# Will this change to a Trainium2 kernel pass its check?

The kernel runs 3 model parts in a row (falcon, hunyuan, whisper) on the 8 cores of one Trainium2 chip. It is written with Tile and Bass and kept as a source tree under src/, which a build step joins into one file. The check builds it, runs it in the instruction-level simulator with the race detector on, and compares the outputs with a reference. The source before the change passes.

## The change

~~~diff
--- a/src/common/handover.py
+++ b/src/common/handover.py
@@ -25,7 +25,7 @@
             n = min(width, self.cols - c0)
             if n > 0:
                 src = rows[64 * h:64 * h + SHARE * n_tiles, :n]
-                tokens_to_all(self.batch, self.x[c][:, :, c0:c0 + n], src)
+                tokens_to_all(self.batch, self.x[c][:, :, c0:c0 + n], src, counted=True)
                 self.sent.append(slice(c0, c0 + n))
                 self.layer.nc.vector.tensor_copy(self.own[at:at + SHARE * n_tiles, c0:c0 + n], src)
     def finish(self, c):
--- a/src/common/memory_map.py
+++ b/src/common/memory_map.py
@@ -71,7 +71,7 @@
     "hunyuan": {
         "cond": (5,), "mod01": (6,), "heads": (7,), "mod2": (7,), "warm": (7,),
         "ln": (0, 1, 2), "qk": (3, 4), "v": (5, 6), "turn": (7,),
-        "early_max": ((0, 1, 2), (3, 4, 5)), "late_max": ((0, 1, 2), (0, 1, 5)), "max": (0, 1), "scores": (2, 4), "row": (7,), "pv": (6,),
+        "early_max": ((4, 6, 7), (0, 1, 2)), "late_max": ((3, 5, 4), (0, 1, 5)), "max": (0, 1), "scores": (2, 4), "row": (7,), "pv": (6,),
         "text": (0, 1), "text_kv": (4, 5), "late_vectors": (6,), "residual": (1, 2), "mix": (3,), "text_gain": (6,), "o": (0, 1, 2),
         "cq": (0, 1), "rms": (2,), "cross": (3, 4, 7, 3, 0, 1, 4, 7), "turn_p": (5,), "cross_pv": (6,), "mix2": (2,),
         "co": (0, 1, 7), "mod345": (3,), "mean": (3,), "gate": (5, 6, 5), "var": (4,), "bias_up": (7,),
--- a/src/common/norms.py
+++ b/src/common/norms.py
@@ -29,14 +29,14 @@
     for bank, on_act, ks in groups:
         for i, k in enumerate(ks):
             scale_shift(L.nc, out(k), bank[:, i, :], scale(k), shift(k), on_act)
-def rms_heads(L, z, out, squares, sums, engine=None, meanwhile=None):
+def head_roots(L, z, squares, sums):
     nc, (rows, heads, width) = L.nc, z.shape
     sums = sums.next()[0:rows, 0:heads]
     for i in range(heads):
         nc.scalar.activation(squares.next()[0:rows, :], z[:, i, :], ACT.Square, accum_out=sums[:, i:i + 1])
     rsqrt(nc, sums, sums, L.eps, 1.0 / width)
-    if meanwhile is not None:
-        meanwhile()
-    (engine or nc.gpsimd).tensor_tensor(out, z, repeated(sums, width), ALU.mult)
+    return sums
+def scale_heads(engine, out, z, roots):
+    engine.tensor_tensor(out, z, repeated(roots, z.shape[2]), ALU.mult)
     return out
 
--- a/src/common/ownership.py
+++ b/src/common/ownership.py
@@ -8,6 +8,6 @@
     send(L, out, in_, alone, rearrange="R (S j) t f -> S (t j) R f", sizes={"j": SHARE, "t": in_.shape[1]})
 def tokens_to_columns(L, out, in_):
     send(L, out, in_, rearrange="R (t j) (S n) -> S (R j) t n", sizes={"j": SHARE, "n": out.shape[2]})
-def tokens_to_all(batch, out, in_):
-    batch.send(out, in_, repeat="R (t a) f -> S (R a) t f", sizes={"t": out.shape[1]})
+def tokens_to_all(batch, out, in_, counted=False):
+    batch.send(out, in_, counted, repeat="R (t a) f -> S (R a) t f", sizes={"t": out.shape[1]})
 
--- a/src/falcon/mlp.py
+++ b/src/falcon/mlp.py
@@ -100,16 +100,15 @@
     end = len(blocks) - 1
     batch_ends = (2, end) if last else (end,)
     L.hand_over.reserve(c, len(batch_ends))
-    L.exchange.open([b.parts for b in blocks] + [b.rows for b in blocks], 2 * len(blocks), counted=True)
+    L.exchange.open([b.parts for b in blocks] + [b.rows for b in blocks], len(blocks) + len(store_after), counted=True)
     def pass_on(n):
-        rows, cols = blocks[n].rows, blocks[n].cols
-        slot = lambda r: rows[:, r, cols]
-        L.hand_over.send(c, slot(0), blocks[n].lo, blocks[n].width)
+        L.hand_over.send(c, blocks[n].rows[:, 0, blocks[n].cols], blocks[n].lo, blocks[n].width)
         if n in batch_ends:
             L.hand_over.finish(c)
-        stored = store_after.get(n)
-        store = (lambda: store_rows(L, stored[0], c, stored[1])) if stored else None
-        to_rank_0(L, slot, slot(0), [rows[:, 1:, cols]], store, in_place=True)
+    def collect(n):
+        rows, lo = store_after[n]
+        slot = lambda r: rows[:, r, :]
+        to_rank_0(L, slot, slot(0), [rows[:, 1:, :]], lambda: store_rows(L, rows, c, lo), in_place=True)
     def compute(n):
         send_partials(L, blocks[n], down_block(L, blocks[n]))
     def finish(n, on_pe=False):
@@ -118,8 +117,9 @@
         guest, enter = L.fill.emit, L.arena.enter
         run_steps(
             (compute, 0), (guest,), (compute, 1), (guest,), (finish, 0), (pass_on, 0), (compute, 2), (guest,), (finish, 1),
-            (compute, 3), (pass_on, 1), (guest,), (compute, 4), (enter, "f_end"),
+            (pass_on, 1), (compute, 3), (guest,), (compute, 4), (enter, "f_end"),
             (guest,), (finish, 2, True), (pass_on, 2), (guest,), (finish, 3, True), (pass_on, 3), (finish, 4, True), (pass_on, 4),
+            (collect, 1), (collect, 2), (collect, 4),
         )
         L.fill.drain()
     else:
@@ -128,6 +128,9 @@
             finish(n)
             if n:
                 pass_on(n - 1)
+            if n - 1 in store_after:
+                collect(n - 1)
         pass_on(end)
+        collect(end)
     L.exchange.close()
 
--- a/src/hunyuan/cross.py
+++ b/src/hunyuan/cross.py
@@ -2,7 +2,7 @@
 from src.common.elementwise import add, mul, repeated
 from src.common.exchange import send
 from src.common.matmul import accumulate, contract, turn, turn_blocks
-from src.common.norms import rms_heads, rsqrt
+from src.common.norms import head_roots, rsqrt, scale_heads
 from src.common.ordering import scoped
 from src.common.softmax import divide_by_sum, negated_max
 from src.common.types import ACT, BF16, F32
@@ -23,7 +23,8 @@
     contract(nc, bank[:], [(L.memT[:, k, 128 * i:128 * i + 128], L.wckv[:, :, k, :]) for k in range(8)])
     add(nc, z[:], bank[:].rearrange("p a (h e) -> p (a h) e", e=E), L.bckv[:].rearrange("p (a e) -> p a e", e=E))
     nc.gpsimd.tensor_copy(L.vc[:, i, :, 0:E], z[:, 2:4, :])
-    L.kn[i] = rms_heads(L, z[:, 0:2, :], L.zn.next()[:, 0:2, :], L.squares, L.square_sums)
+    roots = head_roots(L, z[:, 0:2, :], L.squares, L.square_sums)
+    L.kn[i] = scale_heads(nc.gpsimd, L.zn.next()[:, 0:2, :], z[:, 0:2, :], roots)
 @scoped
 def text_gain(L):
     nc = L.nc
--- a/src/hunyuan/layer.py
+++ b/src/hunyuan/layer.py
@@ -27,7 +27,7 @@
     L.m01, L.part01, L.mod01 = L.keep("m01", [128, 8, 22]), L.keep("part01", [128, 22]), L.keep("mod01", [128, 22])
     L.m2, L.part2 = L.keep("m2", [128, 8, 11]), L.keep("part2", [128, 11])
     L.exchange.reserve([L.m01])
-    first_section(L)
+    first_section(L, behind=x.tile(0)[:, 0:1])
     alloc_qkv_phase(L)
     alloc_heads(L)
     for unit in (begin_mod01, mod01, first_rows, finish_mod01, first_tiles, more_tiles):
@@ -75,10 +75,10 @@
     nc.gpsimd.memset(L.vc[:, :, :, E:E + 1], 1.0)
     nc.gpsimd.memset(L.kc[64:128, :, :], 0.0)
     run_steps(
-        (qkv_norm, L, 0), (qkv_matmul, L, 1), (qk_turn, L, 0), (qkv_norm, L, 1), (qkv_matmul, L, 2), (ln_moments, L, 1, 0, 3),
-        (qk_turn, L, 1), (qkv_norm, L, 2), (qkv_matmul, L, 3), (qk_turn, L, 2), (ln_moments, L, 1, 3), (ln_roots, L, 1),
-        (ln_apply, L, 4), (ln_apply, L, 5), (qkv_norm, L, 3), (mod2, L), (turn_tiles, L, 4, 5), (qkv_matmul, L, 4), (qk_turn, L, 3),
-        (qkv_norm, L, 4), (qkv_matmul, L, 5), (qkv_norm, L, 5), (early_max, L, 1), (qk_turn, L, 4), (qk_turn, L, 5),
+        (qkv_norm, L, 0), (qkv_matmul, L, 1), (qkv_norm, L, 1), (qk_turn, L, 0), (qkv_matmul, L, 2), (qkv_norm, L, 2), (qk_turn, L, 1),
+        (ln_moments, L, 1, 0, 3), (qkv_matmul, L, 3), (qkv_norm, L, 3), (qk_turn, L, 2), (ln_moments, L, 1, 3), (ln_roots, L, 1),
+        (qk_turn, L, 3), (ln_apply, L, 4), (ln_apply, L, 5), (turn_tiles, L, 4, 5), (mod2, L), (early_max, L, 0), (qkv_matmul, L, 4),
+        (qkv_norm, L, 4), (qkv_matmul, L, 5), (qkv_norm, L, 5), (qk_turn, L, 4), (early_max, L, 1), (qk_turn, L, 5),
     )
     self_attention(L, lambda: keep_warm(L, 3, "pv"), lambda: text_turn(L))
 def output(L):
--- a/src/hunyuan/plan.py
+++ b/src/hunyuan/plan.py
@@ -48,13 +48,13 @@
 def head_vectors(L):
     L.head_rows = Rows(L.heads, L.keep("head_rows", [20, E], BF16), tuple(HEAD_COLUMNS), E)
     return [L.head_rows.load(L.ins)]
-def first_section(L):
+def first_section(L, behind):
     L.wm01, m01 = w_mod(L, 0, 2 * D, "w_mod01", pieces=2)
     L.wm2, m2 = w_mod(L, 2 * D, D, "w_mod2")
     w_q, w_k, w_v = w_qkv(L)
     L.stream.section("hunyuan_first", [
-        cond_row(L), [w_q, w_v], m01, [*mod01_bias(L), *head_vectors(L)], m2, [w_k, *qkv_bias(L)],
-    ])
+        cond_row(L), m01, [w_q, w_v], [*mod01_bias(L), *head_vectors(L)], m2, [w_k, *qkv_bias(L)],
+    ], behind=behind)
 def text_section(L):
     L.stream.section("hunyuan_text", [text(L), late_vectors(L)])
 def load_o(L):
--- a/src/hunyuan/qkv.py
+++ b/src/hunyuan/qkv.py
@@ -1,17 +1,16 @@
 from src.common.arena import BankRing, Ring, Shelf
 from src.common.elementwise import add
 from src.common.matmul import accumulate, contract, turn_blocks
-from src.common.norms import normalise, rms_heads, rsqrt, scale_groups, turn_groups
+from src.common.norms import head_roots, normalise, rsqrt, scale_groups, scale_heads, turn_groups
 from src.common.ordering import scoped
 from src.common.types import ACT, BF16, F32, P
-from src.hunyuan.attn import early_max
 from src.hunyuan.config import D, E, KT, NT, SL, T
 GROUPS = (
     (range(0, 4), [(D // 4 * i, D // 4 * (i + 1)) for i in range(4)]),
     (range(4, 6), [(0, 512), (1024, D), (512, 768), (768, 1024)]),
 )
 def alloc_qkv_phase(L):
-    L.xn, L.acc, L.qn = {}, {}, {}
+    L.xn, L.acc, L.qk_z, L.qk_roots = {}, {}, {}, {}
     L.ln_stats = [L.keep("ln_stats", [P, len(tts), 27]) for tts, _ in GROUPS]
     L.st = {tt: stats[:, i, :] for stats, (tts, _) in zip(L.ln_stats, GROUPS) for i, tt in enumerate(tts)}
     L.xh = Ring(L, "xh", [P, D], BF16, 4)
@@ -68,16 +67,17 @@
         contract(nc, v[:], [(h, L.wqkv[2][:, k, :])], opens=k == 0, closes=k == KT - 1)
 @scoped
 def qkv_norm(L, tt):
-    nc, (qk, v), z = L.nc, L.acc[tt], L.z.next()
+    nc, (qk, v) = L.nc, L.acc[tt]
+    z = L.qk_z[tt] = L.z.next()
     by_head = lambda ap: ap.rearrange("p (a e) -> p a e", e=E)
     add(nc, z[:], qk[:].rearrange("p a (h e) -> p (a h) e", e=E), by_head(L.bqkv[:, 0:2 * SL]))
     add(nc, L.V[:, tt, :, 0:E], by_head(v[:]), by_head(L.bqkv[:, 2 * SL:3 * SL]))
-    last = {"engine": nc.vector, "meanwhile": lambda: early_max(L, 0)} if tt == NT - 1 else {}
-    L.qn[tt] = rms_heads(L, z[:], L.zn.next()[:], L.squares, L.square_sums, **last)
+    L.qk_roots[tt] = head_roots(L, z[:], L.squares, L.square_sums)
 @scoped
 def qk_turn(L, tt):
-    nc, bank = L.nc, L.turn_banks.next()
-    turn_blocks(L, bank[0:E], [L.qn[tt][:, i, :] for i in range(4)])
+    nc, bank, zn = L.nc, L.turn_banks.next(), L.zn.next()
+    scale_heads(nc.vector, zn[:], L.qk_z[tt][:], L.qk_roots[tt])
+    turn_blocks(L, bank[0:E], [zn[:, i, :] for i in range(4)])
     cols = slice(P * tt, P * tt + P)
     nc.scalar.copy(L.qT[0:E, :, cols], bank[0:E, 0:2, :])
     nc.scalar.activation(L.kT[0:E, :, cols], bank[0:E, 2:4, :], ACT.Copy, scale=L.gk[:, 0:1])
~~~

## Review

The diff changes the banks of early_max and late_max in memory_map.py and moves early_max calls in layer.py. Where are early_max, late_max, head_roots' old form rms_heads, zn, L.z and square_sums defined and used over the whole of src?

~~~text
$ grep -rnE 'early_max|late_max|rms_heads|\.zn\b|L\.z\b|"zn"|"z"|square_sums|L\.qn\b|turn_banks' src
src/hunyuan/cross.py:5:from src.common.norms import rms_heads, rsqrt
src/hunyuan/cross.py:22:    nc, bank, z = L.nc, L.bank("text_kv", [128, 2, SL], F32, i), L.z.next()
src/hunyuan/cross.py:26:    L.kn[i] = rms_heads(L, z[:, 0:2, :], L.zn.next()[:, 0:2, :], L.squares, L.square_sums)
src/hunyuan/layer.py:9:from src.hunyuan.attn import alloc_attention, early_max, self_attention
src/hunyuan/layer.py:81:        (qkv_norm, L, 4), (qkv_matmul, L, 5), (qkv_norm, L, 5), (early_max, L, 1), (qk_turn, L, 4), (qk_turn, L, 5),
src/hunyuan/attn.py:53:def early_max(L, n):
src/hunyuan/attn.py:55:        maxima(L, n, 0, i, L.bank("early_max", [P, NB], F32, (n, i)))
src/hunyuan/attn.py:70:            maxima(L, n, 1, i, L.bank("late_max", [P, NB], F32, (n, i)))
src/hunyuan/qkv.py:4:from src.common.norms import normalise, rms_heads, rsqrt, scale_groups, turn_groups
src/hunyuan/qkv.py:7:from src.hunyuan.attn import early_max
src/hunyuan/qkv.py:14:    L.xn, L.acc, L.qn = {}, {}, {}
src/hunyuan/qkv.py:18:    L.z = Ring(L, "z", [P, 4, E], F32, 3)
src/hunyuan/qkv.py:19:    L.zn = Ring(L, "zn", [P, 4, E], BF16, 4)
src/hunyuan/qkv.py:21:    L.square_sums = L.kept.ring("square_sums", [P, 4], F32, 4)
src/hunyuan/qkv.py:25:    L.turn_banks = BankRing(L, "turn", [P, 4, P], BF16)
src/hunyuan/qkv.py:71:    nc, (qk, v), z = L.nc, L.acc[tt], L.z.next()
src/hunyuan/qkv.py:75:    last = {"engine": nc.vector, "meanwhile": lambda: early_max(L, 0)} if tt == NT - 1 else {}
src/hunyuan/qkv.py:76:    L.qn[tt] = rms_heads(L, z[:], L.zn.next()[:], L.squares, L.square_sums, **last)
src/hunyuan/qkv.py:79:    nc, bank = L.nc, L.turn_banks.next()
src/hunyuan/qkv.py:80:    turn_blocks(L, bank[0:E], [L.qn[tt][:, i, :] for i in range(4)])
src/common/memory_map.py:37:    "zn": (36, 2.75, "f_end", "h_out"), "z": (43.5, 4.125, "f_end", "h_out"), "text": (127.25, 13.5, "h_qkv", "h_out"),
src/common/memory_map.py:74:        "early_max": ((0, 1, 2), (3, 4, 5)), "late_max": ((0, 1, 2), (0, 1, 5)), "max": (0, 1), "scores": (2, 4), "row": (7,), "pv": (6,),
src/common/norms.py:32:def rms_heads(L, z, out, squares, sums, engine=None, meanwhile=None):
~~~

The grep placed them: early_max and late_max in attn.py lines 53-70, the z, zn, square_sums and turn rings in qkv.py lines 18-25. Which key and query columns does maxima read for each n and part, and does early_max for n 0 need columns that qk_turn has not yet written at its new place in layer.py?

~~~text
$ cat -n src/hunyuan/attn.py | sed -n '1,80p'
1	from src.common.arena import BankRing, Ring
2	from src.common.matmul import contract
3	from src.common.ordering import run_steps, scoped
4	from src.common.ownership import heads_to_tokens
5	from src.common.softmax import divide_by_sum, negated_max
6	from src.common.types import ACT, ALU, BF16, F32, NB, P
7	from src.hunyuan.config import E, NT, SL, T
8	Q = T // 2
9	class Unit:
10	    def __init__(self, L, half, head, mix):
11	        self.half, self.head, self.mix, self.neg = half, head, mix, L.neg.next()
12	def alloc_attention(L):
13	    L.max_banks = BankRing(L, "max", [P, NB], F32)
14	    L.score_banks = BankRing(L, "scores", [P, 2, NB], F32)
15	    L.pt = Ring(L, "pt", [P, NT, Q], BF16, 3)
16	    L.mix = Ring(L, "mix", [P, 3, SL], BF16, 2)
17	    L.neg = L.kept.ring("neg", [P, 3, 2], F32, 4)
18	    L.neg_bf = L.kept.ring("neg_bf", [P, 3], BF16, 4)
19	    L.rec = L.kept.ring("rec", [P, 3], F32, 2)
20	    mixes = [L.mix.next() for _ in range(2)]
21	    L.units = [Unit(L, half, head, mixes[half]) for half in range(2) for head in range(2)]
22	def maxima(L, n, part, i, bank=None):
23	    u, cut = L.units[n], 512 if n < 2 else 384
24	    keys = slice(cut, T) if part else slice(0, cut)
25	    bank = bank or L.max_banks.next()
26	    scores = bank[:, 0:keys.stop - keys.start]
27	    q0 = Q * u.half + P * i
28	    contract(L.nc, scores, [(L.qT[:, u.head, q0:q0 + P], L.kT[:, u.head, keys])])
29	    negated_max(L.nc, u.neg[:, i, part:part + 1], scores)
30	def max_row(L, n):
31	    nc, u, row, neg = L.nc, L.units[n], L.bank("row", [P, Q], F32), L.neg_bf.next()
32	    nc.vector.tensor_tensor(neg[:], u.neg[:, :, 0], u.neg[:, :, 1], ALU.min)
33	    for i in range(3):
34	        contract(nc, row[96:97, P * i:P * i + P], [(neg[:, i:i + 1], L.ident[:])])
35	    nc.scalar.copy(L.qT[96:97, u.head, Q * u.half:Q * u.half + Q], row[96:97, :])
36	def exp_scores(L, n, k):
37	    u, bank = L.units[n], L.score_banks.next()
38	    if k == 0:
39	        u.pt = L.pt.next()
40	    for j in range(2):
41	        keys = slice(P * (2 * k + j), P * (2 * k + j) + P)
42	        contract(L.nc, bank[:, j, 0:Q], [(L.kT[:, u.head, keys], L.qT[:, u.head, Q * u.half:Q * u.half + Q])])
43	    L.nc.scalar.activation(u.pt[:, 2 * k:2 * k + 2, :], bank[:, :, 0:Q], ACT.Exp)
44	def weigh_values(L, n, i):
45	    u = L.units[n]
46	    if i == 0:
47	        u.pv = L.bank("pv", [P, 3, E + 1], F32)
48	    contract(L.nc, u.pv[:, i, :], [(u.pt[:, k, P * i:P * i + P], L.V[:, k, u.head, :]) for k in range(NT)])
49	    if i == 2:
50	        cols = slice(E * u.head, E * u.head + E)
51	        divide_by_sum(L.nc, u.mix[:, :, cols], u.pv[:, :, 0:E], u.pv[:, :, E], L.rec.next()[:])
52	@scoped
53	def early_max(L, n):
54	    for i in range(3):
55	        maxima(L, n, 0, i, L.bank("early_max", [P, NB], F32, (n, i)))
56	@scoped
57	def self_attention(L, second, last):
58	    def E_(n, k):
59	        exp_scores(L, n, k)
60	    def V(n, i):
61	        weigh_values(L, n, i)
62	    def M(n, part, i):
63	        maxima(L, n, part, i)
64	    def R(n):
65	        max_row(L, n)
66	    def X(half):
67	        heads_to_tokens(L, L.mixg[half][:], L.units[2 * half].mix[:], alone=half == 1)
68	    for n in range(2):
69	        for i in range(3):
70	            maxima(L, n, 1, i, L.bank("late_max", [P, NB], F32, (n, i)))
71	        if n == 0:
72	            second()
73	            R(0)
74	    run_steps(
75	        (E_, 0, 0), (R, 1), (M, 2, 0, 0), (E_, 0, 1), (M, 2, 1, 0), (M, 2, 0, 1), (E_, 0, 2), (M, 2, 1, 1), (M, 2, 0, 2),
76	        (E_, 1, 0), (M, 2, 1, 2), (V, 0, 0), (R, 2), (M, 3, 0, 0), (E_, 1, 1), (V, 0, 1), (M, 3, 1, 0), (M, 3, 0, 1),
77	        (E_, 1, 2), (M, 3, 1, 1), (V, 0, 2), (M, 3, 0, 2), (E_, 2, 0), (M, 3, 1, 2), (V, 1, 0), (R, 3),
78	        (E_, 2, 1), (V, 1, 1), (E_, 2, 2), (V, 1, 2), (X, 0),
79	        (E_, 3, 0), (V, 2, 0), (E_, 3, 1), (V, 2, 1), (E_, 3, 2), (last,), (V, 2, 2), (V, 3, 0), (V, 3, 1), (V, 3, 2), (X, 1),
80	    )
~~~

The grep in src showed z as a ring of 3, zn as a ring of 4 and square_sums as a kept ring of 4 in qkv.py. How deep are the rings against the number of tiles that stay open between qkv_norm and qk_turn?

~~~text
$ cat -n src/hunyuan/qkv.py | sed -n '1,80p'
1	from src.common.arena import BankRing, Ring, Shelf
2	from src.common.elementwise import add
3	from src.common.matmul import accumulate, contract, turn_blocks
4	from src.common.norms import normalise, rms_heads, rsqrt, scale_groups, turn_groups
5	from src.common.ordering import scoped
6	from src.common.types import ACT, BF16, F32, P
7	from src.hunyuan.attn import early_max
8	from src.hunyuan.config import D, E, KT, NT, SL, T
9	GROUPS = (
10	    (range(0, 4), [(D // 4 * i, D // 4 * (i + 1)) for i in range(4)]),
11	    (range(4, 6), [(0, 512), (1024, D), (512, 768), (768, 1024)]),
12	)
13	def alloc_qkv_phase(L):
14	    L.xn, L.acc, L.qn = {}, {}, {}
15	    L.ln_stats = [L.keep("ln_stats", [P, len(tts), 27]) for tts, _ in GROUPS]
16	    L.st = {tt: stats[:, i, :] for stats, (tts, _) in zip(L.ln_stats, GROUPS) for i, tt in enumerate(tts)}
17	    L.xh = Ring(L, "xh", [P, D], BF16, 4)
18	    L.z = Ring(L, "z", [P, 4, E], F32, 3)
19	    L.zn = Ring(L, "zn", [P, 4, E], BF16, 4)
20	    L.squares = L.kept.ring("squares", [P, E], BF16, 2)
21	    L.square_sums = L.kept.ring("square_sums", [P, 4], F32, 4)
22	    L.ln_banks = BankRing(L, "ln", [P, 1024], BF16)
23	    L.qk_banks = BankRing(L, "qk", [P, 2, SL], F32)
24	    L.v_banks = BankRing(L, "v", [P, SL], F32)
25	    L.turn_banks = BankRing(L, "turn", [P, 4, P], BF16)
26	def alloc_heads(L):
27	    nc, heads = L.nc, Shelf(L, "heads")
28	    L.qT, L.kT = heads.tile("qT", [P, 2, T], BF16), heads.tile("kT", [P, 2, T], BF16)
29	    L.V = heads.tile("V", [P, NT, 2, E + 1], BF16)
30	    nc.gpsimd.memset(L.qT[64:128, :, :], 0.0)
31	    nc.gpsimd.memset(L.kT[64:128, :, :], 0.0)
32	    nc.gpsimd.memset(L.kT[96:97, :, :], 1.0)
33	    nc.gpsimd.memset(L.V[:, :, :, E:E + 1], 1.0)
34	@scoped
35	def ln_moments(L, group, first=0, last=4):
36	    tts, parts = GROUPS[group]
37	    for i in range(first, last):
38	        for tt in tts:
39	            L.nc.vector.bn_stats(L.st[tt][:, 6 * i:6 * i + 6], L.x.tile(tt)[:, slice(*parts[i])])
40	    if last == len(parts):
41	        for tt in tts:
42	            L.nc.vector.bn_aggr(L.st[tt][:, 24:26], L.st[tt][:, 0:24])
43	@scoped
44	def ln_roots(L, group):
45	    stats = L.ln_stats[group]
46	    rsqrt(L.nc, stats[:, :, 26], stats[:, :, 25], L.eps)
47	@scoped
48	def ln_apply(L, tt):
49	    st = L.st[tt]
50	    L.xn[tt] = L.xh.next()
51	    normalise(L.nc, L.xn[tt][:], L.x.tile(tt), st[:, 24:25], st[:, 26:27])
52	@scoped
53	def turn_tiles(L, *tts):
54	    width = P * len(tts)
55	    view = lambda bank: bank[:, 0:4 * width].rearrange("p (k c) -> p k c", c=width)
56	    groups = [(view(L.ln_banks.next()), act, range(k, min(k + 4, KT))) for k, act in ((0, False), (4, True), (8, False))]
57	    turn_groups(L, groups, lambda k: [L.xn[tt][:, k::KT] for tt in tts])
58	    cols = slice(P * tts[0], P * tts[0] + width)
59	    scale, shift = (lambda k: L.mod01[:, KT + k:KT + k + 1]), (lambda k: L.mod01[:, k:k + 1])
60	    scale_groups(L, groups, lambda k: L.hT[:, k, cols], scale, shift)
61	@scoped
62	def qkv_matmul(L, tt):
63	    nc = L.nc
64	    qk, v = L.acc[tt] = L.qk_banks.next(), L.v_banks.next()
65	    for k in range(KT):
66	        h = L.hT[:, k, P * tt:P * tt + P]
67	        accumulate(nc, [(qk[:, i, :], h, L.wqkv[i][:, k, :], i == 0 and k == 0, k == KT - 1) for i in range(2)])
68	        contract(nc, v[:], [(h, L.wqkv[2][:, k, :])], opens=k == 0, closes=k == KT - 1)
69	@scoped
70	def qkv_norm(L, tt):
71	    nc, (qk, v), z = L.nc, L.acc[tt], L.z.next()
72	    by_head = lambda ap: ap.rearrange("p (a e) -> p a e", e=E)
73	    add(nc, z[:], qk[:].rearrange("p a (h e) -> p (a h) e", e=E), by_head(L.bqkv[:, 0:2 * SL]))
74	    add(nc, L.V[:, tt, :, 0:E], by_head(v[:]), by_head(L.bqkv[:, 2 * SL:3 * SL]))
75	    last = {"engine": nc.vector, "meanwhile": lambda: early_max(L, 0)} if tt == NT - 1 else {}
76	    L.qn[tt] = rms_heads(L, z[:], L.zn.next()[:], L.squares, L.square_sums, **last)
77	@scoped
78	def qk_turn(L, tt):
79	    nc, bank = L.nc, L.turn_banks.next()
80	    turn_blocks(L, bank[0:E], [L.qn[tt][:, i, :] for i in range(4)])
~~~

With cut 512 and q0 from 0 to 256 for units 0 and 1, early_max reads columns 0 to 511, tiles 0 to 3, so qk_turn 3 suffices; z has 3 slots. Following the changed file memory_map.py, where do z, zn, the stream weights and the banks sit, and which tiles overlap them and until when?

~~~text
$ cat -n src/common/memory_map.py | sed -n '1,80p'
1	from src.common.types import KB
2	SBUF_BYTES = 207 * KB + 512
3	PHASES = (
4	    "f_ln", "f_att0", "f_att1", "f_up0", "f_down0", "f_up1", "f_down1", "f_end",
5	    "h_qkv", "h_att", "h_out", "h_cq", "h_co", "h_norm", "h_up", "h_down",
6	    "w_self", "w_cross", "w_mlp",
7	)
8	class Region:
9	    def __init__(self, lo, size, first, last):
10	        self.lo, self.size, self.used = int(lo), int(size), 0
11	        self.first, self.last = PHASES.index(first), PHASES.index(last)
12	def regions_of(layer, table):
13	    return {f"{layer}.{name}": Region(lo * KB, size * KB, first, last) for name, (lo, size, first, last) in table.items()}
14	FALCON = {
15	    "w_q": (0, 8, "f_ln", "f_att1"), "w_k": (8, 8, "f_ln", "f_att1"), "w_v": (16, 8, "f_ln", "f_att1"),
16	    "qk": (24, 8, "f_ln", "f_att1"), "v": (32, 4.5, "f_ln", "f_att1"), "alibi": (36.5, 16, "f_ln", "f_att1"),
17	    "w_o": (52.5, 64, "f_ln", "f_att1"),
18	    "early": (116.5, 32, "f_ln", "f_ln"),
19	    "neg": (148.5, 12, "f_ln", "f_att1"), "weights": (160.5, 6, "f_ln", "f_att1"), "wT": (166.5, 6, "f_ln", "f_att1"),
20	    "hag01": (172.5, 16, "f_ln", "f_att0"), "hag2": (188.5, 8, "f_ln", "f_att1"),
21	    "ln": (196.5, 2, "f_ln", "f_ln"), "keep": (198.5, 7.5, "f_ln", "f_end"),
22	    "x2_0": (116.5, 4, "f_att1", "f_down0"), "x2_1": (120.5, 4, "f_att1", "f_end"),
23	    "xn2": (124.5, 2, "f_att1", "f_up0"), "send2": (126.5, 4, "f_att0", "f_up0"),
24	    "b_down": (130.5, 2, "f_att1", "f_up0"), "b_o": (196.5, 2, "f_att0", "f_up0"),
25	    "w_up0": (132.5, 16, "f_att0", "f_up1"), "w_up1": (0, 16, "f_up0", "f_up1"), "w_down": (16, 32, "f_up0", "f_down1"),
26	    "h2_0": (172.5, 16, "f_att1", "f_up0"), "h2_1": (52.5, 16, "f_up0", "f_up1"),
27	    "hid_0": (188.5, 8, "f_up0", "f_down0"), "hid_1": (68.5, 8, "f_up1", "f_down1"),
28	    "stage": (76.5, 16, "f_down0", "f_end"), "parts": (94.5, 16, "f_down0", "f_end"),
29	    "rows": (148.5, 16, "f_down0", "f_end"), "sum4": (168.5, 8, "f_down0", "f_end"),
30	}
31	HUNYUAN = {
32	    "x_lo": (176.5, 11, "f_down0", "h_qkv"), "x_hi": (52.5, 5.5, "f_down1", "h_qkv"), "x_own": (124.5, 2.75, "f_down0", "h_out"),
33	    "w_q": (48, 3.78125, "f_down1", "h_qkv"), "w_k": (11, 3.78125, "f_down1", "h_qkv"), "w_v": (188.5, 3.78125, "f_down1", "h_qkv"),
34	    "w_mod01": (127.25, 11, "f_down1", "f_down1"), "w_mod2": (140.75, 5.5, "f_down1", "h_qkv"),
35	    "b_qkv": (58, 1.03125, "f_down1", "h_qkv"), "keep": (194, 4.5, "f_down1", "h_down"), "heads": (110.5, 8.09375, "f_down1", "h_att"),
36	    "xh": (0, 11, "f_down1", "h_qkv"), "hT": (16, 16.5, "f_end", "h_qkv"),
37	    "zn": (36, 2.75, "f_end", "h_out"), "z": (43.5, 4.125, "f_end", "h_out"), "text": (127.25, 13.5, "h_qkv", "h_out"),
38	    "pt": (176.5, 13.5, "h_att", "h_att"), "mix": (190, 2.0625, "h_att", "h_att"),
39	    "Kall": (94.25, 8, "h_qkv", "h_co"), "Vall": (102.25, 5.5625, "h_qkv", "h_co"), "mixg": (78.5, 5.5, "h_qkv", "h_out"),
40	    "w_o": (146.25, 30.25, "h_qkv", "h_out"), "w_cq": (0, 30.25, "h_att", "h_cq"), "w_co": (48, 30.25, "h_att", "h_co"),
41	    "keep2": (198.5, 5.125, "h_qkv", "h_down"),
42	    "mixT": (30.5, 2.0625, "h_out", "h_out"), "u": (33, 3, "h_out", "h_out"),
43	    "xpT": (113.3125, 4.125, "h_out", "h_up"), "x1T": (117.4375, 4.125, "h_out", "h_co"), "x1b": (121.5625, 2.0625, "h_out", "h_cq"),
44	    "cross": (30.5, 17.4375, "h_cq", "h_norm"), "w_mod345": (127.25, 16.5, "h_cq", "h_co"), "w_up": (146.25, 16.5, "h_cq", "h_up"),
45	    "qc": (78.5, 3, "h_cq", "h_co"), "cT": (81.5, 2.0625, "h_cq", "h_norm"), "x2rows": (83.5625, 2.75, "h_cq", "h_up"),
46	    "rall": (86.3125, 3, "h_cq", "h_up"), "x2tok": (89.3125, 2.0625, "h_cq", "h_down"), "cAll": (176.5, 16.5, "h_cq", "h_up"),
47	    "gate": (0, 5.5, "h_co", "h_norm"), "w_down": (5.5, 16.5, "h_norm", "h_down"), "hid": (22, 9, "h_up", "h_down"),
48	    "part": (31, 8.25, "h_down", "h_down"), "u3": (39.25, 4.5, "h_up", "h_up"), "xb": (45.5, 2.0625, "h_up", "h_up"),
49	    "t4": (39.25, 5.5, "h_down", "h_down"), "o": (44.75, 0.75, "h_down", "h_down"),
50	    "recv": (48, 16.5, "h_up", "h_down"), "outg": (64.5, 13.75, "h_up", "h_down"),
51	}
52	WHISPER = {
53	    "x": (162.75, 2.75, "h_up", "w_self"), "rows": (165.5, 4, "h_up", "w_mlp"),
54	    "w_k": (91.5, 6.25, "h_up", "w_self"), "w_v": (97.75, 6.25, "h_up", "w_self"), "w_q": (104, 6.25, "h_up", "w_self"),
55	    "gb_a": (110.25, 2.5, "h_up", "w_self"), "gb_cm": (142.5, 2.5, "h_up", "w_self"), "w_o": (138.75, 3.75, "h_up", "w_self"),
56	    "w_ck": (117.5, 6.25, "h_up", "w_cross"), "mem": (123.75, 15, "h_up", "w_cross"),
57	    "w_cq": (146.25, 6.25, "h_down", "w_cross"), "w_cv": (152.5, 6.25, "h_down", "w_cross"), "w_co": (158.75, 3.75, "h_down", "w_cross"),
58	    "w_up": (176.5, 12.5, "h_down", "w_mlp"), "w_down": (48, 12.5, "w_self", "w_mlp"),
59	    "memT": (0, 15, "w_self", "w_cross"), "Vaug": (15, 7.5, "w_self", "w_cross"), "KTp": (22.5, 4.5, "w_self", "w_cross"),
60	    "act_self": (78.5, 8.25, "h_down", "w_self"),
61	    "rec": (27, 15.75, "w_self", "w_mlp"), "act": (60.5, 18, "w_self", "w_mlp"), "act2": (78.5, 3.5, "w_cross", "w_mlp"),
62	    "pT": (189, 5.75, "w_cross", "w_cross"),
63	    "const": (169.5, 2.5, "h_up", "w_mlp"), "keep": (194.75, 3, "w_self", "w_mlp"),
64	}
65	PROGRAM = {"const": (206, 1.5, "f_ln", "w_mlp")}
66	REGIONS = {
67	    **regions_of("falcon", FALCON), **regions_of("hunyuan", HUNYUAN), **regions_of("whisper", WHISPER), **regions_of("program", PROGRAM),
68	}
69	PSUM = {
70	    "falcon": {"acc": (0, 1), "s": (2, 3, 4), "pt": (5, 6), "o": (7,), "mlp": (0, 2, 1, 3), "sum": (7, 6), "warm": (7,)},
71	    "hunyuan": {
72	        "cond": (5,), "mod01": (6,), "heads": (7,), "mod2": (7,), "warm": (7,),
73	        "ln": (0, 1, 2), "qk": (3, 4), "v": (5, 6), "turn": (7,),
74	        "early_max": ((0, 1, 2), (3, 4, 5)), "late_max": ((0, 1, 2), (0, 1, 5)), "max": (0, 1), "scores": (2, 4), "row": (7,), "pv": (6,),
75	        "text": (0, 1), "text_kv": (4, 5), "late_vectors": (6,), "residual": (1, 2), "mix": (3,), "text_gain": (6,), "o": (0, 1, 2),
76	        "cq": (0, 1), "rms": (2,), "cross": (3, 4, 7, 3, 0, 1, 4, 7), "turn_p": (5,), "cross_pv": (6,), "mix2": (2,),
77	        "co": (0, 1, 7), "mod345": (3,), "mean": (3,), "gate": (5, 6, 5), "var": (4,), "bias_up": (7,),
78	        "up": (0, 1, 2, 3, 4, 5), "rows": (6, 7), "down": ((0, 1, 2), (3, 4, 5)), "sum": (0,),
79	    },
80	    "whisper": {"k0": (0,), "k1": (1,), "k2": (2,), "t0": (3,), "S0": (4,), "S0a": (4,), "S0b": (5,), "S1": (6,), "S1a": (6,), "S1b": (7,)},
~~~

The qkv.py lines show z next in qkv_norm and square_sums 4 deep; the diff moves zn next from qkv_norm to qk_turn. Which code defines the arena, rings, bank allocation, stream sections, exchange and hand over, so that the release rule for a bank and the counted argument can be read?

~~~text
$ grep -rnE 'def (section|next|bank|keep|open|send|reserve|finish|close|enter|scoped|to_rank_0|run_steps|store_rows|late|tile)\b|^class |counted|behind' src/common
src/common/handover.py:4:class RowsHandOver:
src/common/handover.py:9:    def tile(self, t):
src/common/handover.py:14:    def reserve(self, c, batches=1):
src/common/handover.py:20:    def send(self, c, rows, lo, width):
src/common/handover.py:31:    def finish(self, c):
src/common/handover.py:34:class ColumnsHandOver:
src/common/handover.py:37:    def reserve(self):
src/common/handover.py:40:    def send(self, part):
src/common/arena.py:4:class Arena:
src/common/arena.py:11:    def enter(self, first, last=None):
src/common/arena.py:16:    def tile(self, name, shape, dtype, region, at=0):
src/common/arena.py:22:    def bank(self, name, shape, dtype, bank):
src/common/arena.py:25:    def close(self):
src/common/arena.py:28:class Shelf:
src/common/arena.py:36:    def tile(self, name, shape, dtype):
src/common/arena.py:40:class Ring:
src/common/arena.py:44:    def next(self):
src/common/arena.py:49:class BankRing:
src/common/arena.py:52:    def next(self):
src/common/stream.py:3:class Load:
src/common/stream.py:9:class Gate:
src/common/stream.py:14:    def open(self, engine, ap):
src/common/stream.py:16:class ActFirst:
src/common/stream.py:22:class Stream:
src/common/stream.py:30:    def section(self, name, items, after=None, behind=None):
src/common/stream.py:31:        if behind is not None:
src/common/stream.py:32:            hold_until(self.nc.sync, behind)
src/common/stream.py:49:    def plain(self, name, loads, behind=None):
src/common/stream.py:51:            if behind is not None:
src/common/stream.py:52:                hold_until(self.nc.sync, behind)
src/common/stream.py:59:    def close(self, ins):
src/common/memory_map.py:8:class Region:
src/common/constants.py:4:class Constants:
src/common/vectors.py:5:class Columns:
src/common/vectors.py:13:class Rows:
src/common/weights.py:7:class Weight:
src/common/exchange.py:4:class Exchange:
src/common/exchange.py:7:    def reserve(self, buffers, sends=1):
src/common/exchange.py:9:    def open(self, buffers, sends, counted=False):
src/common/exchange.py:15:        self.block = self.tc.collective(replica_groups=CHIP, shared_outs=shared, sems=sends + counted)
(62 lines in all)
~~~

The map put z at 43.5 and zn at 36 KB from f_end and x_lo at 176.5 from f_down0. The grep named exchange.py line 9: how does open turn sends and counted into semaphores, and what does send count?

~~~text
$ cat -n src/common/exchange.py | sed -n '1,75p'
1	from concourse import bass
2	from concourse.libnrt import TRN2_NUM_CORES_PER_NODE, PhysicalAddress, get_dma_mask_from_physical, logical_to_physical_core_id
3	from src.common.types import CHIP, ENG, N_CORES
4	class Exchange:
5	    def __init__(self, tc):
6	        self.tc, self.nc, self.block, self.cc, self.reserved = tc, tc.nc, None, None, []
7	    def reserve(self, buffers, sends=1):
8	        self.reserved.append((buffers, sends))
9	    def open(self, buffers, sends, counted=False):
10	        self.close()
11	        for more, n in self.reserved:
12	            buffers, sends = [*buffers, *more], sends + n
13	        self.reserved.clear()
14	        shared = list({b.tensor.name: b[:] for b in buffers}.values())
15	        self.block = self.tc.collective(replica_groups=CHIP, shared_outs=shared, sems=sends + counted)
16	        self.cc = self.block.__enter__()
17	        self.count_sem = self.cc.sems[-1] if counted else None
18	        self.left, self.counted, self.sources = list(self.cc.sems[:sends]), 0, []
19	    def close(self):
20	        if self.block is not None:
21	            assert not self.left, f"{len(self.left)} sends of the block were not made"
22	            if self.sources:
23	                self.cc.wait_inc(self.count_sem, self.counted, acquire_for_writing=self.sources, block_collective=True)
24	            self.block.__exit__(None, None, None)
25	            self.block = None
26	    def take_sem(self):
27	        return self.left.pop(0)
28	    def beside_signals(self, inst):
29	        for signal in self.cc.barrier_signals:
30	            self.tc.declare_no_dep(inst.ins, signal, reason="a part that this core alone writes")
31	class Batch:
32	    def __init__(self, L):
33	        self.exchange, self.sem, self.inc = L.exchange, L.exchange.take_sem(), 0
34	    def send(self, out, in_, counted=False, **pattern):
35	        x = self.exchange
36	        how = {"local_sem": x.count_sem} if counted else {}
37	        self.inc += x.cc.remote_dma_broadcast_einops(out, in_, remote_sem=self.sem, **how, **pattern)
38	        if counted:
39	            x.counted += x.nc.gpsimd.remote_dma_broadcast_local_sem_inc
40	            x.sources.append(in_)
41	    def wait(self, buffers, alone=False):
42	        self.exchange.cc.wait_inc(self.sem, self.inc, acquire=buffers, block_collective=alone)
43	def send(L, out, in_, alone=False, **pattern):
44	    batch = Batch(L)
45	    batch.send(out, in_, **pattern)
46	    batch.wait([out], alone)
47	def gather(L, out, in_):
48	    send(L, out, in_, repeat="R p f -> S p R f")
49	def scatter(L, out, in_, alone=False):
50	    send(L, out, in_, alone, rearrange="R p S f -> S p R f")
51	ARMS = 2 * TRN2_NUM_CORES_PER_NODE
52	def rank_of(arm):
53	    return arm.logical % N_CORES
54	def core_at(arm, rank):
55	    logical = (arm.logical - rank_of(arm) + rank) % TRN2_NUM_CORES_PER_NODE
56	    return PhysicalAddress.from_phys(logical_to_physical_core_id(logical, arm.node_id_4, trn_type="TRN2"))
57	def engines_to(source, target):
58	    return get_dma_mask_from_physical(source.phys, target.phys)
59	def to_rank_0(L, slot, in_, acquire, store=None, in_place=False):
60	    x, sem, arrive = L.exchange, L.exchange.take_sem(), {}
61	    for arm in x.tc.SwitchCoreId([ENG.Pool, ENG.SP] if store else [ENG.Pool], n=ARMS):
62	        rank, root = rank_of(arm), core_at(arm, 0)
63	        masks = {r: engines_to(core_at(arm, r), root) for r in range(in_place, N_CORES)}
64	        arrive.setdefault(rank, sum(m.bit_count() for m in masks.values()))
65	        assert arrive[rank] == sum(m.bit_count() for m in masks.values())
66	        if rank in masks:
67	            trigger = x.cc.remote_dma(
68	                slot(rank), in_, remote_sem=sem, pid=root.pnc, routing_id=root.rid, dma_engine_mask=masks[rank]
69	            )
70	            if in_place:
71	                x.beside_signals(trigger)
72	        if rank == 0:
73	            x.cc.wait_inc(sem, arrive[rank], acquire=acquire)
74	            if store:
75	                store()
~~~

The grep in src/common put the hand over, tile and reserve in handover.py lines 4-40. How many sends does reserve promise, which batch does counted reach, and what does finish wait on?

~~~text
$ cat -n src/common/handover.py | sed -n '1,50p'
1	from src.common.exchange import Batch, gather
2	from src.common.ownership import SHARE, tokens_to_all
3	from src.common.types import BF16, N_CORES, P
4	class RowsHandOver:
5	    HALF = 1024
6	    def __init__(self, layer, regions, chunks, cols, own_region):
7	        self.layer, self.regions, self.chunks, self.cols, self.own_region = layer, regions, chunks, cols, own_region
8	        self.x = {}
9	    def tile(self, t):
10	        c = 0
11	        while t >= self.chunks[c]:
12	            t, c = t - self.chunks[c], c + 1
13	        return self.x[c][:, t, :]
14	    def reserve(self, c, batches=1):
15	        self.x[c] = self.layer.sb("x", [P, self.chunks[c], self.cols], BF16, self.regions[c])
16	        if c == 0:
17	            self.own = self.layer.sb("x_own", [SHARE * sum(self.chunks), self.cols], BF16, self.own_region)
18	        self.layer.exchange.reserve([self.x[c]], batches)
19	        self.batch, self.sent = None, []
20	    def send(self, c, rows, lo, width):
21	        n_tiles, at = self.chunks[c], SHARE * sum(self.chunks[:c])
22	        self.batch = self.batch or Batch(self.layer)
23	        for h in range(2):
24	            c0 = self.HALF * h + lo
25	            n = min(width, self.cols - c0)
26	            if n > 0:
27	                src = rows[64 * h:64 * h + SHARE * n_tiles, :n]
28	                tokens_to_all(self.batch, self.x[c][:, :, c0:c0 + n], src)
29	                self.sent.append(slice(c0, c0 + n))
30	                self.layer.nc.vector.tensor_copy(self.own[at:at + SHARE * n_tiles, c0:c0 + n], src)
31	    def finish(self, c):
32	        self.batch.wait([self.x[c][:, t, cols] for t in range(self.chunks[c]) for cols in self.sent])
33	        self.batch, self.sent = None, []
34	class ColumnsHandOver:
35	    def __init__(self, layer, region, rows, width):
36	        self.layer, self.region, self.rows, self.width = layer, region, rows, width
37	    def reserve(self):
38	        self.buffer = self.layer.sb("x", [P, N_CORES, self.width], BF16, self.region)
39	        self.layer.exchange.reserve([self.buffer])
40	    def send(self, part):
41	        gather(self.layer, self.buffer[:], part)
42	    def all_rows(self):
43	        return self.buffer[:].rearrange("p r f -> p (r f)")
44	    def x(self, cols):
45	        return self.all_rows()[:self.rows, :cols]
~~~

The diff rewrites the down phase: open now promises len(blocks) + len(store_after) sends, and collect sends rows[:, 0, :] and acquires rows[:, 1:, :] on rank 0. Following that hunk, which blocks, rows slots, columns and store_after keys exist, and who reads slot 0 of rows?

~~~text
$ cat -n src/falcon/mlp.py | sed -n '56,134p'
56	    width, hid = block.width, L.hid[block.c]
57	    stage = L.sb("stage", [P, 2, CT, width], BF16, "stage", block.at)
58	    tokens = lambda f, i: hid[f][:].rearrange("p (r i) -> p i r", i=CT)[:, i, :]
59	    cols = lambda f: L.w_down[:, f, :].rearrange("p (h n) -> p h n", h=2)[:, :, block.lo:block.lo + width]
60	    steps = []
61	    for i, bank in enumerate(L.mlp_banks):
62	        ps = bank[:, :2 * width].rearrange("p (h n) -> p h n", h=2)
63	        empty = lambda i=i, ps=ps: L.nc.scalar.copy(stage[:, :, i, :], ps)
64	        steps.append(Step(bank, ps, [(tokens(f, i), cols(f)) for f in range(FT)], empty, [stage] if i == CT - 1 else []))
65	    L.pipelines.run("down", steps, [*hid, *L.w_down.tiles()])
66	    return stage
67	def send_partials(L, block, stage):
68	    batch = Batch(L)
69	    for h in range(2):
70	        batch.send(block.parts[64 * h:64 * h + 64], stage[:, h], counted=True, rearrange="R (S a) i f -> S (a i) R f")
71	    batch.wait([block.parts[:]])
72	def finish_block(L, block, on_pe=False):
73	    width, parts, out = block.width, block.parts, block.rows[:, 0, block.cols]
74	    residual = L.x2[block.c][:].rearrange("p n f -> p (n f)")[:, block.lo:block.lo + width]
75	    if on_pe:
76	        how = {"bank": L.bank("sum", [P, width], F32, block.slot % 2)[:]}
77	    else:
78	        how = {"scratch": L.sb("sum4", [P, 4, width], F32, "sum4", 4 * KB * (block.slot % 2))[:]}
79	    L.exchange.beside_signals(finish_sums(L, out, parts, residual, **how))
80	def store_rows(L, rows, c, lo):
81	    out = L.out[c * CTOK:(c + 1) * CTOK, :].rearrange("(t r a) (h n) -> h t a r n", t=CT, r=N_CORES, h=2)
82	    for h in range(2):
83	        for t in range(CT):
84	            p0 = 64 * h + SHARE * t
85	            L.nc.sync.dma_start(out=out[h, t, :, :, lo:lo + rows.shape[2]], in_=rows[p0:p0 + SHARE])
86	def blocks_of(L, c):
87	    stores = [(HB, HB), (HB,), (HB // 2, HB // 2)] if c == CHUNKS - 1 else [(HB, HB), (HB, HB)]
88	    blocks, store_after, lo = [], {}, 0
89	    for widths in stores:
90	        store_lo = lo
91	        rows = L.sb("rows", [P, N_CORES, sum(widths)], BF16, "rows", 2 * N_CORES * lo)
92	        for width in widths:
93	            blocks.append(Block(L, c, lo, width, len(blocks), rows, lo - store_lo))
94	            lo += width
95	        store_after[len(blocks) - 1] = (rows, store_lo)
96	    return blocks, store_after
97	def down_chunk(L, c):
98	    last = c == CHUNKS - 1
99	    blocks, store_after = blocks_of(L, c)
100	    end = len(blocks) - 1
101	    batch_ends = (2, end) if last else (end,)
102	    L.hand_over.reserve(c, len(batch_ends))
103	    L.exchange.open([b.parts for b in blocks] + [b.rows for b in blocks], 2 * len(blocks), counted=True)
104	    def pass_on(n):
105	        rows, cols = blocks[n].rows, blocks[n].cols
106	        slot = lambda r: rows[:, r, cols]
107	        L.hand_over.send(c, slot(0), blocks[n].lo, blocks[n].width)
108	        if n in batch_ends:
109	            L.hand_over.finish(c)
110	        stored = store_after.get(n)
111	        store = (lambda: store_rows(L, stored[0], c, stored[1])) if stored else None
112	        to_rank_0(L, slot, slot(0), [rows[:, 1:, cols]], store, in_place=True)
113	    def compute(n):
114	        send_partials(L, blocks[n], down_block(L, blocks[n]))
115	    def finish(n, on_pe=False):
116	        finish_block(L, blocks[n], on_pe)
117	    if last:
118	        guest, enter = L.fill.emit, L.arena.enter
119	        run_steps(
120	            (compute, 0), (guest,), (compute, 1), (guest,), (finish, 0), (pass_on, 0), (compute, 2), (guest,), (finish, 1),
121	            (compute, 3), (pass_on, 1), (guest,), (compute, 4), (enter, "f_end"),
122	            (guest,), (finish, 2, True), (pass_on, 2), (guest,), (finish, 3, True), (pass_on, 3), (finish, 4, True), (pass_on, 4),
123	        )
124	        L.fill.drain()
125	    else:
126	        for n in range(end + 1):
127	            compute(n)
128	            finish(n)
129	            if n:
130	                pass_on(n - 1)
131	        pass_on(end)
132	    L.exchange.close()
~~~

The mlp.py and exchange.py lines answered: five or four blocks plus keys 1, 2, 4 or 1, 3 match the promised sends, and reserve adds the hand over. The diff changes first_section and the step list of layer.py: where are alloc_attention, mod2, text and first_section placed, and after which hand over?

~~~text
$ cat -n src/hunyuan/layer.py | sed -n '14,93p'
14	from src.hunyuan.mlp import (
15	    alloc_ffn, down_finish, down_matmul, gate_rows, own_gate, prepare_up, residual_rows, split_gate, up_first, up_second,
16	)
17	from src.hunyuan.output import centre, co_part, o_group, residual_base, spread, turn_mix
18	from src.hunyuan.plan import first_section, load_down, load_mod345_up, load_o, second_section, text_section
19	from src.hunyuan.qkv import alloc_heads, alloc_qkv_phase, ln_apply, ln_moments, ln_roots, qk_turn, qkv_matmul, qkv_norm, turn_tiles
20	from src.hunyuan.vectors import mod_finish, mod_matvec, silu_cond, turn_head_vectors, turn_vectors
21	COLS = [slice(128 * j, 128 * j + 128) for j in range(33)]
22	def start(L, x, x_next, host):
23	    L.x, L.x_next = x, x_next
24	    L.eps, L.modT = L.eps_of[EPS], L.keep("modT", [128, 66])
25	    L.cols = Columns(L.keep("cols", [128, sum(COLUMNS.values())]), COLUMNS)
26	    L.heads = Columns(L.keep("heads", [E, sum(HEAD_COLUMNS.values())]), HEAD_COLUMNS)
27	    L.m01, L.part01, L.mod01 = L.keep("m01", [128, 8, 22]), L.keep("part01", [128, 22]), L.keep("mod01", [128, 22])
28	    L.m2, L.part2 = L.keep("m2", [128, 8, 11]), L.keep("part2", [128, 11])
29	    L.exchange.reserve([L.m01])
30	    first_section(L)
31	    alloc_qkv_phase(L)
32	    alloc_heads(L)
33	    for unit in (begin_mod01, mod01, first_rows, finish_mod01, first_tiles, more_tiles):
34	        host.fill.add(unit, L)
35	def begin_mod01(L):
36	    silu_cond(L)
37	    ln_moments(L, 0)
38	def mod01(L):
39	    mod_matvec(L, "mod01", L.wm01, [slice(t, D, KT) for t in range(KT)], L.part01[:])
40	    gather(L, L.m01[:], L.part01[:])
41	    ln_roots(L, 0)
42	    turn_head_vectors(L)
43	def first_rows(L):
44	    for tt in range(4):
45	        ln_apply(L, tt)
46	def finish_mod01(L):
47	    mod_finish(L, L.m01[:], L.mod01[:], L.b01[:])
48	    scale = L.mod01[:, KT:]
49	    L.nc.vector.tensor_scalar(scale, scale, 1.0, None, ALU.add)
50	def first_tiles(L):
51	    L.hT = L.sb("hT", [128, KT, T], BF16, "hT")
52	    turn_tiles(L, 0, 1)
53	def more_tiles(L):
54	    turn_tiles(L, 2, 3)
55	    qkv_matmul(L, 0)
56	def mod2(L):
57	    mod_matvec(L, "mod2", L.wm2, COLS[0:KT], L.part2[:])
58	    gather(L, L.m2[:], L.part2[:])
59	def mod345(L):
60	    mod_matvec(L, "mod345", L.wm345, COLS, L.part345[:])
61	    gather(L, L.m345[:], L.part345[:])
62	def add_b_co(L):
63	    add(L.nc, L.x1T[:], L.x1T[:], repeated(L.cols("b_co", 0, KT), OWN))
64	def attention(L):
65	    nc = L.nc
66	    L.Kall = L.sb("Kall", [128, 8, 2, M_TXT], BF16, "Kall")
67	    L.Vall = L.sb("Vall", [128, 8, 2, 2, E + 1], BF16, "Vall")
68	    L.mixg = Ring(L, "mixg", [HALF, 8, SL], BF16, 2).all()
69	    L.exchange.open([L.m2, L.Kall, L.Vall, *L.mixg], 5)
70	    text_section(L)
71	    load_o(L)
72	    alloc_attention(L)
73	    L.kc = L.keep("kc", [128, 2, M_TXT], BF16)
74	    L.vc = L.keep("vc", [128, 2, 2, E + 1], BF16)
75	    nc.gpsimd.memset(L.vc[:, :, :, E:E + 1], 1.0)
76	    nc.gpsimd.memset(L.kc[64:128, :, :], 0.0)
77	    run_steps(
78	        (qkv_norm, L, 0), (qkv_matmul, L, 1), (qk_turn, L, 0), (qkv_norm, L, 1), (qkv_matmul, L, 2), (ln_moments, L, 1, 0, 3),
79	        (qk_turn, L, 1), (qkv_norm, L, 2), (qkv_matmul, L, 3), (qk_turn, L, 2), (ln_moments, L, 1, 3), (ln_roots, L, 1),
80	        (ln_apply, L, 4), (ln_apply, L, 5), (qkv_norm, L, 3), (mod2, L), (turn_tiles, L, 4, 5), (qkv_matmul, L, 4), (qk_turn, L, 3),
81	        (qkv_norm, L, 4), (qkv_matmul, L, 5), (qkv_norm, L, 5), (early_max, L, 1), (qk_turn, L, 4), (qk_turn, L, 5),
82	    )
83	    self_attention(L, lambda: keep_warm(L, 3, "pv"), lambda: text_turn(L))
84	def output(L):
85	    nc = L.nc
86	    gate = Gate(L.tc, "cross_values")
87	    second_section(L, gate)
88	    nc.scalar.preload_act_table_set("natural_log_exp_and_others")
89	    L.xpT = L.sb("xpT", [128, KT, OWN], F32, "xpT")
90	    L.x1T = L.sb("x1T", [128, KT, OWN], F32, "x1T")
91	    L.x1b = L.sb("x1b", [128, KT, OWN], BF16, "x1b")
92	    L.mixT = L.sb("mixT", [128, KT, OWN], BF16, "mixT")
93	    L.u = Ring(L, "u", [128, 4, OWN], F32, 2)
~~~

The layer.py lines show alloc_attention before the steps; the diff's step list puts qk_turn 3 and mod2 ahead of early_max 0. Open are the gate, whose hold_until stream.py lines 31-32 call, and counted increments: where are hold_until, start, reserve and down_chunk called, and in which order?

~~~text
$ grep -rnE 'hold_until|[^_a-z]start\(|down_chunk\(|up_chunk\(|local_sem_inc|\.enter\(|hand_over|\(enter,|def (run_steps|scoped|enter|bank)\b|exchange\.(open|close)' src
src/hunyuan/layer.py:22:def start(L, x, x_next, host):
src/hunyuan/layer.py:69:    L.exchange.open([L.m2, L.Kall, L.Vall, *L.mixg], 5)
src/hunyuan/layer.py:116:    L.exchange.open([L.m345, *L.cAll, L.rall, L.x2tok], 6)
src/hunyuan/layer.py:149:    L.exchange.open([*L.recv, *L.outg.values()], 2 * NT - 1)
src/whisper/layer.py:36:def start(L, x, host):
src/whisper/layer.py:54:    L.exchange.open(receive_buffers(L, Shelf(L, "rec")), 10)
src/whisper/layer.py:72:    L.exchange.close()
src/schedule.py:12:    falcon.start(F, x1)
src/schedule.py:19:    hunyuan.start(H, x1, x2, host=F)
src/schedule.py:33:    whisper.start(W, x2, host=H)
src/common/arena.py:10:        self.enter(PHASES[0])
src/common/arena.py:11:    def enter(self, first, last=None):
src/common/arena.py:22:    def bank(self, name, shape, dtype, bank):
src/common/stream.py:1:from src.common.ordering import hold_until, start_after
src/common/stream.py:6:    def start(self, nc):
src/common/stream.py:15:        hold_until(engine, ap).then_inc(self.sem, 1)
src/common/stream.py:32:            hold_until(self.nc.sync, behind)
src/common/stream.py:45:                    for dma in self.start(load):
src/common/stream.py:52:                hold_until(self.nc.sync, behind)
src/common/stream.py:54:                for _ in self.start(load):
src/common/stream.py:56:    def start(self, load):
src/common/stream.py:58:        return load.start(self.nc)
src/common/exchange.py:39:            x.counted += x.nc.gpsimd.remote_dma_broadcast_local_sem_inc
src/common/program.py:18:    def bank(self, use, shape, dtype, i=0):
src/common/ordering.py:2:def scoped(fn):
src/common/ordering.py:13:def hold_until(engine, ap):
src/common/ordering.py:15:def run_steps(*steps):
src/falcon/traffic.py:13:    L.exchange.open([L.recv[0]], 1)
src/falcon/traffic.py:15:    L.exchange.open(L.h2[0], 4)
src/falcon/traffic.py:17:    L.exchange.open([L.recv[1]], 1)
src/falcon/traffic.py:21:    L.exchange.open(L.h2[1], 4)
src/falcon/layer.py:61:    w.add("up_0", up_chunk(L, 0), 60)
src/falcon/layer.py:63:def start(L, hand_over):
src/falcon/layer.py:64:    nc, L.hand_over = L.nc, hand_over
src/falcon/layer.py:83:    L.exchange.open(L.hag, LN_SHARES)
src/falcon/layer.py:90:        down_chunk(L, c)
src/falcon/mlp.py:11:def up_chunk(L, c):
src/falcon/mlp.py:97:def down_chunk(L, c):
src/falcon/mlp.py:102:    L.hand_over.reserve(c, len(batch_ends))
src/falcon/mlp.py:103:    L.exchange.open([b.parts for b in blocks] + [b.rows for b in blocks], 2 * len(blocks), counted=True)
(44 lines in all)
~~~

Those 40 lines show down_chunk's call at falcon/layer.py 90 and start in schedule.py 19, but no order between chunk 0 and start, so the gate stays open. From exchange.py line 23: what does acquire_for_writing release, given that rows slot 0 is now a counted source while to_rank_0 also reads it?

~~~text
$ grep -rnE 'acquire_for_writing|remote_dma_broadcast_local_sem_inc|MAX_SEM|max_sem|SEM_MAX' lib/concourse
(library or docs, not printed)
~~~

The lib grep did not show how a to_rank_0 source is freed, so that stays open. schedule.py lines 12-33 hold the starts: does chunk 0's hand over precede hunyuan.start, so that x.tile(0) exists for the gate?

~~~text
$ cat -n src/schedule.py | sed -n '1,45p'
1	from src.common.handover import ColumnsHandOver, RowsHandOver
2	from src.common.program import Layer
3	from src.falcon import layer as falcon
4	from src.hunyuan import layer as hunyuan
5	from src.whisper import layer as whisper
6	def run(program):
7	    F, H, W = (Layer(program, name, out) for name, out in zip(("falcon", "hunyuan", "whisper"), program.outs))
8	    x1 = RowsHandOver(H, ("x_lo", "x_hi"), (4, 2), 1408, "x_own")
9	    x2 = ColumnsHandOver(W, "x", 96, 176)
10	    enter = program.arena.enter
11	    enter("f_ln", "f_up0")
12	    falcon.start(F, x1)
13	    falcon.first_half(F)
14	    enter("f_down0")
15	    falcon.down(F, 0)
16	    enter("f_up1")
17	    falcon.up(F, 1)
18	    enter("f_down1")
19	    hunyuan.start(H, x1, x2, host=F)
20	    falcon.down(F, 1)
21	    enter("h_qkv", "h_att")
22	    hunyuan.attention(H)
23	    enter("h_out")
24	    hunyuan.output(H)
25	    enter("h_cq", "h_co")
26	    hunyuan.cross(H)
27	    enter("h_norm")
28	    hunyuan.second_norm(H)
29	    enter("h_up")
30	    whisper.load(W)
31	    hunyuan.up(H)
32	    enter("h_down")
33	    whisper.start(W, x2, host=H)
34	    hunyuan.down(H)
35	    enter("w_self")
36	    whisper.self_attend(W)
37	    enter("w_cross")
38	    whisper.cross_attend(W)
39	    enter("w_mlp")
40	    whisper.mlp_and_store(W)
41	    program.close()
~~~

The schedule lines answered the gate: falcon.down(F, 0) on line 15 precedes hunyuan.start on line 19, so x.tile(0) exists and the wait that acquires it is emitted before the gate. How the source of to_rank_0 is freed and how the arena recycles banks were not read and stay open. Does the changed kernel pass the check?

## Verdict

1. Earlier early_max: maxima part 0 for units 0 and 1 reads query columns 0 to 383 and keys 0 to 511, which is tiles 0 to 3. The new list puts qk_turn 3 before early_max 0, and alloc_attention precedes the steps, so no unwritten kT column is read.
2. Banks: by their alternation, tile 3 used qk bank 4 and v bank 6, both read by qkv_norm 3. Bank 7 served qk_turn 3 and mod2. All these readers are emitted before early_max 0. Tile 4 takes 3 and 5, tile 5 then 4 and 6. late_max 3, 5, 4 follows qkv_norm 5. The recycling in arena.py was not read.
3. Rings: z now lives until qk_turn. Tile 3 reuses tile 0's slot after qk_turn 0, tile 4 tile 1's after qk_turn 1, tile 5 tile 2's after qk_turn 2. square_sums has 4 slots, and tile 4 reuses tile 0's after qk_turn 0.
4. Sends: the last chunk promises 5 + 3 plus 2 reserved, and makes 5 partials, 3 collects and 2 batches, besides the reserved m01. The other chunk promises 4 + 2 plus 1. Batch.send adds each counted send to the total that close waits for.
5. Gate: schedule.py lines 15 and 19 put chunk 0's finish before the gate on SP.
6. Open and weighed as the largest risk: freeing of the to_rank_0 source rows, now sent later. The old code also sent its last block just before close, so this likely stays ordered.

Forecast: passes.

## The check

~~~text
tile_stack_falcon_hunyuan_whisper.py: 49 modules, 2963 lines
Relative error of output 0 in the simulator: 4.727e-03
Relative error of output 1 in the simulator: 5.481e-03
Relative error of output 2 in the simulator: 7.037e-03
1 passed
~~~

## What the pass rests on

The changed kernel passed, with the largest relative error 7.037e-03 on output 2, and that output does not show why. The order of qk_turn 3 and early_max 0 in layer.py matters, since maxima reads keys 384 to 511. How do the step lines read now, and which line holds both steps?

~~~text
$ cat -n src/hunyuan/layer.py | sed -n '64,84p'
64	def attention(L):
65	    nc = L.nc
66	    L.Kall = L.sb("Kall", [128, 8, 2, M_TXT], BF16, "Kall")
67	    L.Vall = L.sb("Vall", [128, 8, 2, 2, E + 1], BF16, "Vall")
68	    L.mixg = Ring(L, "mixg", [HALF, 8, SL], BF16, 2).all()
69	    L.exchange.open([L.m2, L.Kall, L.Vall, *L.mixg], 5)
70	    text_section(L)
71	    load_o(L)
72	    alloc_attention(L)
73	    L.kc = L.keep("kc", [128, 2, M_TXT], BF16)
74	    L.vc = L.keep("vc", [128, 2, 2, E + 1], BF16)
75	    nc.gpsimd.memset(L.vc[:, :, :, E:E + 1], 1.0)
76	    nc.gpsimd.memset(L.kc[64:128, :, :], 0.0)
77	    run_steps(
78	        (qkv_norm, L, 0), (qkv_matmul, L, 1), (qkv_norm, L, 1), (qk_turn, L, 0), (qkv_matmul, L, 2), (qkv_norm, L, 2), (qk_turn, L, 1),
79	        (ln_moments, L, 1, 0, 3), (qkv_matmul, L, 3), (qkv_norm, L, 3), (qk_turn, L, 2), (ln_moments, L, 1, 3), (ln_roots, L, 1),
80	        (qk_turn, L, 3), (ln_apply, L, 4), (ln_apply, L, 5), (turn_tiles, L, 4, 5), (mod2, L), (early_max, L, 0), (qkv_matmul, L, 4),
81	        (qkv_norm, L, 4), (qkv_matmul, L, 5), (qkv_norm, L, 5), (qk_turn, L, 4), (early_max, L, 1), (qk_turn, L, 5),
82	    )
83	    self_attention(L, lambda: keep_warm(L, 3, "pv"), lambda: text_turn(L))
84	def output(L):
~~~

The lines show qk_turn 3 at the head of layer.py line 80 and early_max 0 later on that line, both emitted in list order. Heads starts at 110.5 KB inside falcon's w_o region, 52.5 to 116.5 KB, so old bytes lie under kT. Does the kernel fail when early_max 0 stands before qk_turn 3?

The step order in layer.py line 80 guards the key columns: qk_turn 3 writes kT columns 384 to 511, and early_max 0 contracts columns 0 to 511. When early_max 0 is emitted first, no write of those columns in rows 0 to 63 precedes its read. The heads shelf starts in the region that falcon's w_o held until f_att1, so the matmuls should read bytes last written through w_o: a bad read, not a data race.

~~~diff
--- a/src/hunyuan/layer.py
+++ b/src/hunyuan/layer.py
@@ -77,7 +77,7 @@
     run_steps(
         (qkv_norm, L, 0), (qkv_matmul, L, 1), (qkv_norm, L, 1), (qk_turn, L, 0), (qkv_matmul, L, 2), (qkv_norm, L, 2), (qk_turn, L, 1),
         (ln_moments, L, 1, 0, 3), (qkv_matmul, L, 3), (qkv_norm, L, 3), (qk_turn, L, 2), (ln_moments, L, 1, 3), (ln_roots, L, 1),
-        (qk_turn, L, 3), (ln_apply, L, 4), (ln_apply, L, 5), (turn_tiles, L, 4, 5), (mod2, L), (early_max, L, 0), (qkv_matmul, L, 4),
+        (early_max, L, 0), (qk_turn, L, 3), (ln_apply, L, 4), (ln_apply, L, 5), (turn_tiles, L, 4, 5), (mod2, L), (qkv_matmul, L, 4),
         (qkv_norm, L, 4), (qkv_matmul, L, 5), (qkv_norm, L, 5), (qk_turn, L, 4), (early_max, L, 1), (qk_turn, L, 5),
     )
     self_attention(L, lambda: keep_warm(L, 3, "pv"), lambda: text_turn(L))
~~~

The build should succeed and the run should stop with a bad read in the matmul of maxima, reading kT columns 384 to 511: likely "potentially conflicting with" naming falcon's w_o, else "uninitialized".

~~~text
tile_stack_falcon_hunyuan_whisper.py: 49 modules, 2963 lines
E   concourse.bass_interp.WorkerFailure: Worker process crashed during simulation: 1 (exit code 1), 2 (exit code 1), 3 (exit code 1), 4 (exit code 1), 5 (exit code 1), 6 (exit code 1), 7 (exit code 1), 8 (exit code 1)
E   Worker 1 raised RuntimeError: Attempt to read data for sbuf tensor kT_432_4424 (id: 288) accessed memory that's potentially conflicting with
E     - w_o_44_173 (debug: Some(OpDebugInfo(OpDebugInfoData { op_name: None, tensorizer_id: None, filename: Some("tile_stack_falcon_hunyuan_whisper.py"), lineno: Some(136), bass_funcname: Some("common_arena__Arena.tile"), kernel_name: Some("test_tile_stack_falcon_hunyuan_whisper:timed_kernel"), 
E    [len(self.mem_ids) = 621]
E   caused by RuntimeError: in instruction I-6777: OpDebugInfo(OpDebugInfoData { op_name: None, tensorizer_id: None, filename: Some("tile_stack_falcon_hunyuan_whisper.py"), lineno: Some(319), bass_funcname: Some("common_matmul__contract"), kernel_name: Some("test_tile_stack_falcon_hunyuan_whisper:timed_kernel/hunyuan_attn__early_max_0"), 
E   (The other workers' errors are in this exception's `raised`, and on stderr.)
1 failed
~~~

## Why

In src/hunyuan/attn.py, early_max 0 contracts columns 0 to 511 of the tile kT, token tiles 0 to 3; in src/hunyuan/layer.py the change still emits it after qk_turn 3, which writes columns 384 to 511. With early_max 0 moved ahead of qk_turn 3, all eight workers crashed; worker 1 reported a read of kT potentially conflicting with w_o, in a contract of early_max 0. The memory map places heads, which holds kT, partly over falcon's w_o. The runs do not isolate the new PSUM banks, the counted sends, the gate or the later collects; these passed together. In these runs, early_max 0 held where every qk_turn whose key columns it reads came before it, and failed where qk_turn 3 came after it.

Read before the verdict: src/hunyuan/attn.py:1-80, src/hunyuan/qkv.py:1-80, src/common/memory_map.py:1-80, src/common/exchange.py:1-75, src/common/handover.py:1-50, src/falcon/mlp.py:56-134, src/hunyuan/layer.py:14-93, src/schedule.py:1-45.
